# Will this change to a Trainium2 kernel pass its check?

The kernel runs 4 model parts in a row (deberta, fastc, griffin, zamba) on the 8 cores of one Trainium2 chip. It is written with Tile and Bass and kept as a source tree under src/, which a build step joins into one file. The check builds it, runs it in the instruction-level simulator with the race detector on, and compares the outputs with a reference. The source before the change passes.

## The change

~~~diff
--- a/src/common/fold.py
+++ b/src/common/fold.py
@@ -1,6 +1,6 @@
 from src.common.kit import BF, F32
 from src.common.taps import diagonals
-BANKS = (5, 6)
+BANKS = (4, 5)
 def gains(k, name, n, col):
     diag = k.sb(name, [128, n, 128], BF)
     diagonals(k, diag[:], 128, col)
--- a/src/common/softmax.py
+++ b/src/common/softmax.py
@@ -33,7 +33,7 @@
         del jobs[:per_step]
 def scores(k, banks, u):
     ps, q, key = banks.take([128, 1024], F32), u.q(), u.key()
-    warm.on(k, ps[:, :512], 1)
+    warm.on(k, ps[:, :512], 2)
     for lo, hi in ((0, 512), (512, KEYS)):
         k.nc.tensor.matmul(ps[:, lo:hi], lhsT=q, rhs=key[:, lo:hi], start=True, stop=True)
     return ps[:, :KEYS]
--- a/src/fastc/plan.py
+++ b/src/fastc/plan.py
@@ -54,5 +54,5 @@
         Load("f_qkv", [128, KD, c], pieces, "d.end", "f.qkv"), whole("f_wo", [64, 8, D], wo, "d.end", "f.out"),
         whole("f_pw1", [128, KD, 1024], tiles("w_pw1"), "d.end", "f.conv"), whole("f_pw2", [128, KD, D], tiles("w_pw2"), "d.end", "f.conv"),
     ]
-    return ffn(1, "d.out", "f.ffn1") + mid + ffn(2, "d.end", "f.ffn2")
+    return ffn(1, "d.out", "f.ffn1") + mid + ffn(2, "f.qkv", "f.ffn2")
 
--- a/src/schedule.py
+++ b/src/schedule.py
@@ -47,20 +47,20 @@
     d_output.run(k)
     d_mlp.run(k, lambda: f_inputs.build(k))
     z_inputs.patterns(k)
-def build_later_layers(k):
-    g_inputs.build(k)
+def before_griffin(k):
+    k.idle(4)
     z_inputs.build(k)
 def fastc(k):
     y0 = export.rows(k, 0, 96, 768)
     f_qkv.expect(k, y0)
-    f_ffn.first(k, lambda: build_later_layers(k))
+    f_ffn.first(k, lambda: g_inputs.build(k))
     f_qkv.run(k)
     f_attention.run(k)
     export.store(k, 0, y0)
     f_output.run(k)
     f_conv.run(k)
     g_inputs.fold_weights(k)
-    f_ffn.second(k, lambda: k.idle(4))
+    f_ffn.second(k, lambda: before_griffin(k))
     g_inproj.expect(k)
     f_tail.run(k)
 def griffin(k):
@@ -94,6 +94,7 @@
     z_inproj.project(k)
     z_inproj.residual(k)
     z_inproj.convolution(k)
+    z_ssd.prepare(k)
     g_mlp.finish(k, 1)
     k.window.deliver(g_mlp.rows(k)[:])
     k.idle(8)
@@ -102,7 +103,8 @@
     z_ssd.run(k)
     z_output.residual_rows(k)
     z_output.squares(k)
-    z_output.project(k)
+    for t in range(2):
+        z_output.project(k, t)
     z_output.norm_factors(k)
     k.open(*y3)
     for t in range(2):
--- a/src/zamba/output.py
+++ b/src/zamba/output.py
@@ -5,7 +5,8 @@
 from src.zamba.config import D, EPS, HEADS, INNER, TOKENS
 TT, OWN, N = TOKENS // 128, D // 8, 512
 def expect(k, root):
-    k.open(root, got=k.sb("z_got", [128, 8, TT * OWN])[:], ss=k.sb("zo_ss8", [8, TOKENS], F32)[:])
+    k.t["z_gots"] = [k.sb("z_got", [128, 8, OWN]) for _ in range(TT)]
+    k.open(root, **{f"got{t}": got[:] for t, got in enumerate(k["z_gots"])}, ss=k.sb("zo_ss8", [8, TOKENS], F32)[:])
 def residual_rows(k):
     ps, x = k.ps(6, [128, TT, OWN], BF), k.sb("z_xrows", [128, TT, OWN])
     for t in range(TT):
@@ -14,21 +15,19 @@
     k.nc.vector.tensor_copy(out=x[:], in_=ps[:])
 def squares(k):
     k.window.post("ss", rms.own_squares(k, "zo", 6, [m[:] for m in k["z_mgs"]])[:], repeat="R p t -> S (R p) t")
-def project(k):
+def project(k, t):
     nc, mo = k.nc, k["z_mo"]
-    banks, part = Banks(k, [0, 1, 2, 3]), k.sb("z_part", [128, 8, TT, OWN])
+    banks, part = Banks(k, [0, 1, 2, 3]), k.sb("z_part", [128, 8, OWN])
     for c in range(D // N):
-        w = k.stream.get(f"z_wo{c // 2}")
-        for t in range(TT):
-            ps = banks.take([128, N], F32)
-            for h in range(HEADS):
-                nc.tensor.matmul(ps[:], lhsT=mo[:, h, t * 128 : (t + 1) * 128], rhs=w[:, h, c % 2 * N : (c % 2 + 1) * N], start=h == 0, stop=h == HEADS - 1)
-            out, src = part[:, 2 * c : 2 * c + 2, t, :], ps[:].rearrange("p (s f) -> p s f", s=2)
-            if t:
-                nc.scalar.copy(out=out, in_=src)
-            else:
-                nc.vector.tensor_copy(out=out, in_=src)
-    k.window.post("got", part[:].rearrange("p s t f -> p (s t f)"), rearrange="R p (S n) -> S p R n")
+        w, ps = k.stream.get(f"z_wo{c // 2}"), banks.take([128, N], F32)
+        for h in range(HEADS):
+            nc.tensor.matmul(ps[:], lhsT=mo[:, h, t * 128 : (t + 1) * 128], rhs=w[:, h, c % 2 * N : (c % 2 + 1) * N], start=h == 0, stop=h == HEADS - 1)
+        out, src = part[:, 2 * c : 2 * c + 2, :], ps[:].rearrange("p (s f) -> p s f", s=2)
+        if c % 2:
+            nc.scalar.copy(out=out, in_=src)
+        else:
+            nc.vector.tensor_copy(out=out, in_=src)
+    k.window.post(f"got{t}", part[:], rearrange="R p S f -> S p R f")
 def norm_factors(k):
     ps, r = k.ps(7, [128, TT], F32), k.sb("z_rstd", [128, TT], F32)
     for t in range(TT):
@@ -37,7 +36,7 @@
     k.nc.gpsimd.tensor_tensor(out=r[:], in0=r[:], in1=k["neghalf"][:].broadcast_to([128, TT]), op=ALU.pow)
 def finish(k, t):
     ps, out = k.ps(t, [128, OWN], F32), k.sb("y3", [128, OWN])
-    add_up(k, ps[:], k["z_got"][:, :, t * OWN : (t + 1) * OWN])
+    add_up(k, ps[:], k["z_gots"][t])
     k.nc.vector.scalar_tensor_tensor(out=out[:], in0=ps[:], scalar=k["z_rstd"][:, t : t + 1], in1=k["z_xrows"][:, t, :], op0=ALU.mult, op1=ALU.add)
     return out
 
--- a/src/zamba/plan.py
+++ b/src/zamba/plan.py
@@ -8,16 +8,16 @@
 def spans():
     s = Span
     out = [
-        s("z_h", KB * ROW, "g.in", "z.ssd"), s("z_ss8", 2 * ROW, "g.in", "z.proj"), s("z_x", 2 * ROW, "z.proj", "z.out"), s("z_wf", KB * COLS * 2, "g.in", "z.ssd"), s("z_gains", 2 * KB * 256, "f.ffn1", "z.ssd"),
-        s("z_diag", TAPS * TILES * 256, "f.ffn1", "z.conv"), s("z_mask", 384 * 2, "d.end", "z.ssd"), s("z_sel", HEADS * 512, "d.end", "z.ssd"), s("z_one", 4 * TOKENS, "d.end", "z.ssd"),
-        s("z_negA", 4, "f.ffn1", "z.ssd"), s("z_skip", 4 * HEADS, "f.ffn1", "z.ssd"), s("z_skip16", 2 * HEADS, "d.in", "f.ffn1"),
+        s("z_h", KB * ROW, "g.in", "z.ssd"), s("z_ss8", 2 * ROW, "g.in", "z.proj"), s("z_x", 2 * ROW, "z.proj", "z.out"), s("z_wf", KB * COLS * 2, "g.in", "z.ssd"), s("z_gains", 2 * KB * 256, "f.ffn2", "z.ssd"),
+        s("z_diag", TAPS * TILES * 256, "f.ffn2", "z.conv"), s("z_mask", 384 * 2, "d.end", "z.ssd"), s("z_sel", HEADS * 512, "d.end", "z.ssd"), s("z_one", 4 * TOKENS, "d.end", "z.ssd"),
+        s("z_negA", 4, "f.ffn2", "z.ssd"), s("z_skip", 4 * HEADS, "f.ffn2", "z.ssd"), s("z_skip16", 2 * HEADS, "d.in", "f.ffn2"),
         s("z_gz", HEADS * ROW, "z.conv", "z.ssd"), s("z_t", 2 * ROW, "z.conv", copies=3), s("z_u", TILES * (TOKENS + PAD + 1) * 2, "z.proj", "z.conv"),
-        s("z_uc", TILES * ROW, "z.conv", "z.ssd"), s("z_dt", 2 * ROW, "z.proj", "z.ssd", copies=3), s("z_run", 64, "z.ssd"),
+        s("z_uc", TILES * ROW, "z.conv", "z.ssd"), s("z_dt", 2 * ROW, "z.proj", "z.ssd", copies=3), s("z_run", 64, "z.conv", "z.ssd"),
         s("z_G", 384 * 2, "z.ssd"), s("z_fade", 384 * 2, "z.ssd", copies=4), s("z_link", 384 * 2, "z.ssd", copies=2),
         s("z_vd", 2 * HEADS * 256, "z.ssd"), s("z_mg", 2 * ROW, "z.ssd", copies=8), s("z_mo", HEADS * ROW, "z.ssd", "z.out"),
-        s("z_part", FT * ROW, "z.out"), s("z_xrows", 2 * ROW, "z.ssd", "z.end"), s("z_rstd", 8, "z.out", "z.end"), s("y3", ROW, "z.end", copies=2), s("z_got", 16 * ROW, "z.proj", "z.end"), s("zo_ss8", 2 * ROW, "z.proj", "z.end"),
+        s("z_part", FT // 2 * ROW, "z.out", copies=2), s("z_xrows", 2 * ROW, "z.ssd", "z.end"), s("z_rstd", 8, "z.out", "z.end"), s("y3", ROW, "z.end", copies=2), s("z_got", 8 * ROW, "z.proj", "z.end", copies=2), s("zo_ss8", 2 * ROW, "z.proj", "z.end"),
     ]
-    out += Columns.spans("z_cols", 16 + TAPS * TILES + HEADS + 2, "d.in", "f.ffn1", "z.end")
+    out += Columns.spans("z_cols", 16 + TAPS * TILES + HEADS + 2, "d.in", "f.ffn2", "z.end")
     return out + rms.spans("z", TOKENS, "g.end", "z.ssd") + rms.spans("zo", TOKENS, "z.ssd", "z.end")
 def columns(k):
     def v(name):
--- a/src/zamba/ssd.py
+++ b/src/zamba/ssd.py
@@ -4,7 +4,7 @@
 BLOCKS = ((0, 0, 256), (1, 256, 128))
 def token_columns(k):
     dt, run = k["z_dts"]
-    ps, cols = k.ps(6, [128, 2, 2 * HEADS], F32), k.sb("z_run", [128, 2, 2 * HEADS], F32)
+    ps, cols = k.ps(3, [128, 2, 2 * HEADS], F32), k.sb("z_run", [128, 2, 2 * HEADS], F32)
     for b in range(2):
         for i, t in enumerate((run, dt)):
             k.nc.tensor.transpose(ps[:, b, i * HEADS : (i + 1) * HEADS], t[:, b * 128 : (b + 1) * 128], k["ident32"][:HEADS, :HEADS])
@@ -20,23 +20,27 @@
         for h in range(HEADS):
             k.nc.vector.tensor_scalar(out=vd[:, b, h, :], in0=ps[:, h, :], scalar1=cols[:, b, HEADS + h : HEADS + h + 1], scalar2=None, op0=ALU.mult)
     return vd
-def fades(k, cols):
-    nc, banks, out = k.nc, Banks(k, [0, 1]), []
-    run = k["z_dts"][1]
-    for h in range(HEADS):
-        ps, fade = banks.take([128, 384], F32), k.sb("z_fade", [128, 384])
+def prepare(k):
+    nc, run = k.nc, k["z_dts"][1]
+    k.t["z_cols3"], k.t["z_spreads"] = token_columns(k), []
+    for h, bank in enumerate((0, 1, 6, 7)):
+        ps = k.ps(bank, [128, 384], F32)
         for b, lo, n in BLOCKS:
             nc.tensor.matmul(ps[:, lo : lo + n], lhsT=k["z_sel"][:, h, :], rhs=run[:, TOKENS - n :], start=b == 0, stop=False, skip_group_check=True)
         nc.tensor.matmul(ps[:], lhsT=k["ident"][:], rhs=k["z_mask"][:], start=False, stop=True, skip_group_check=True)
+        k["z_spreads"].append(ps)
+def fades(k, cols):
+    out = []
+    for h, ps in enumerate(k["z_spreads"]):
+        fade = k.sb("z_fade", [128, 384])
         for b, lo, n in BLOCKS:
-            nc.scalar.activation(out=fade[:, lo : lo + n], in_=ps[:, lo : lo + n], func=AF.Exp, bias=cols[:, b, h : h + 1], scale=1.0)
+            k.nc.scalar.activation(out=fade[:, lo : lo + n], in_=ps[:, lo : lo + n], func=AF.Exp, bias=cols[:, b, h : h + 1], scale=1.0)
         out.append(fade)
     return out
 def run(k):
-    nc, uc = k.nc, k["z_uc"]
-    cols = token_columns(k)
+    nc, uc, cols = k.nc, k["z_uc"], k["z_cols3"]
     put, get = uc[:, HEADS, :], uc[:, HEADS + 1, :]
-    ps, G = k.ps(7, [128, 384], F32), k.sb("z_G", [128, 384])
+    ps, G = k.ps(2, [128, 384], F32), k.sb("z_G", [128, 384])
     for b, lo, n in BLOCKS:
         nc.tensor.matmul(ps[:, lo : lo + n], lhsT=put[:, b * 128 : (b + 1) * 128], rhs=get[:, TOKENS - n :], start=True, stop=True)
     nc.vector.tensor_copy(out=G[:], in_=ps[:])
~~~

## Review

No result is on hand yet; the change moves fold banks, plan phases, the zamba ssd PSUM banks and the output project posts. What is the order of phases around the changed calls?

~~~text
$ cat -n src/schedule.py | sed -n '1,80p'
1	from contextlib import ExitStack
2	from src.common import consts, export, mlp, warm
3	from src.common.arena import Arena
4	from src.common.kit import AF, ALU, Kit, ds
5	from src.common.stream import Stream
6	from src.deberta import attention as d_attention
7	from src.deberta import inputs as d_inputs
8	from src.deberta import mlp as d_mlp
9	from src.deberta import output as d_output
10	from src.deberta import plan as d_plan
11	from src.deberta import qkv as d_qkv
12	from src.deberta.config import STAGES as D_STAGES
13	from src.fastc import attention as f_attention
14	from src.fastc import conv as f_conv
15	from src.fastc import ffn as f_ffn
16	from src.fastc import inputs as f_inputs
17	from src.fastc import output as f_output
18	from src.fastc import plan as f_plan
19	from src.fastc import qkv as f_qkv
20	from src.fastc import tail as f_tail
21	from src.fastc.config import STAGES as F_STAGES
22	from src.griffin import channels as g_channels
23	from src.griffin import inproj as g_inproj
24	from src.griffin import inputs as g_inputs
25	from src.griffin import mlp as g_mlp
26	from src.griffin import output as g_output
27	from src.griffin import plan as g_plan
28	from src.griffin import recurrent as g_recurrent
29	from src.griffin.config import STAGES as G_STAGES
30	from src.zamba import inproj as z_inproj
31	from src.zamba import inputs as z_inputs
32	from src.zamba import output as z_output
33	from src.zamba import plan as z_plan
34	from src.zamba import ssd as z_ssd
35	from src.zamba.config import STAGES as Z_STAGES
36	STAGES = D_STAGES + F_STAGES + G_STAGES + Z_STAGES
37	def load_inputs(k):
38	    d_inputs.load(k)
39	    f_inputs.load(k)
40	    g_inputs.load(k)
41	    z_inputs.load(k)
42	def deberta(k):
43	    d_inputs.turn_x(k)
44	    d_qkv.first(k)
45	    d_attention.run(k)
46	    f_inputs.patterns(k)
47	    d_output.run(k)
48	    d_mlp.run(k, lambda: f_inputs.build(k))
49	    z_inputs.patterns(k)
50	def build_later_layers(k):
51	    g_inputs.build(k)
52	    z_inputs.build(k)
53	def fastc(k):
54	    y0 = export.rows(k, 0, 96, 768)
55	    f_qkv.expect(k, y0)
56	    f_ffn.first(k, lambda: build_later_layers(k))
57	    f_qkv.run(k)
58	    f_attention.run(k)
59	    export.store(k, 0, y0)
60	    f_output.run(k)
61	    f_conv.run(k)
62	    g_inputs.fold_weights(k)
63	    f_ffn.second(k, lambda: k.idle(4))
64	    g_inproj.expect(k)
65	    f_tail.run(k)
66	def griffin(k):
67	    y1 = export.rows(k, 1, 96, 512)
68	    z_inputs.fold_weights(k)
69	    g_inproj.gather(k)
70	    g_channels.expect(k, y1, **z_inproj.destinations(k))
71	    g_inproj.prepare(k)
72	    k.idle(6)
73	    parts = [g_inproj.project(k, half) for half in range(2)]
74	    k.window.deliver(k["y1"][:])
75	    k.table(AF.Exp)
76	    k.idle(4)
77	    sums = [g_recurrent.gates(k, half, banks) for half, banks in enumerate(((0, 1, 2), (3, 4, 7)))]
78	    for half in range(2):
79	        g_recurrent.scan(k, half, sums[half], *parts[half])
80	    for half in range(2):
~~~

Lines 42 to 80 of schedule.py gave the order up to griffin, with fold_weights in two places, but not its end. What follows line 80: the zamba order and the setup of arena and stream?

~~~text
$ cat -n src/schedule.py | sed -n '80,128p'
80	    for half in range(2):
81	        g_output.project(k, half)
82	        k.idle(2)
83	    export.store(k, 1, y1)
84	    g_mlp.down(k, 0, g_mlp.hidden(k, 0))
85	def zamba(k):
86	    y2, y3 = export.columns(k, 2, 4, 128), [export.tile(k, 3, t, 256) for t in range(2)]
87	    hid = g_mlp.hidden(k, 1)
88	    g_mlp.finish(k, 0)
89	    z_inproj.gather(k)
90	    g_mlp.down(k, 1, hid)
91	    z_inproj.norm_factor(k)
92	    k.idle(len(k.jobs) - 8)
93	    z_output.expect(k, y2)
94	    z_inproj.project(k)
95	    z_inproj.residual(k)
96	    z_inproj.convolution(k)
97	    g_mlp.finish(k, 1)
98	    k.window.deliver(g_mlp.rows(k)[:])
99	    k.idle(8)
100	    z_inproj.gate(k)
101	    export.store(k, 2, y2)
102	    z_ssd.run(k)
103	    z_output.residual_rows(k)
104	    z_output.squares(k)
105	    z_output.project(k)
106	    z_output.norm_factors(k)
107	    k.open(*y3)
108	    for t in range(2):
109	        k.window.deliver(z_output.finish(k, t)[:], t)
110	    k.window.close()
111	    for t in range(2):
112	        export.store(k, 3, y3[t], 128 * t)
113	def run(tc, ins, outs):
114	    k = Kit(tc, ins, outs)
115	    k.add, k.ds = ALU.add, ds
116	    with ExitStack() as stack:
117	        spans = consts.spans(STAGES[0], STAGES[-1]) + warm.spans(STAGES[0], STAGES[-1]) + mlp.spans("d.mlp", "f.ffn2") + d_plan.spans() + f_plan.spans() + g_plan.spans() + z_plan.spans()
118	        loads = d_plan.loads(k.ins) + f_plan.loads(k.ins) + g_plan.loads(k.ins) + z_plan.loads(k)
119	        k.arena = Arena(tc, stack, spans + [load.span() for load in loads], STAGES)
120	        k.stream = Stream(k, loads)
121	        stack.enter_context(tc.manual_schedule())
122	        consts.build(k)
123	        warm.build(k)
124	        load_inputs(k)
125	        deberta(k)
126	        fastc(k)
127	        griffin(k)
128	        zamba(k)
~~~

How does the arena place a span, what does it do with phases and copies, and how does it bind PSUM banks?

~~~text
$ cat -n src/common/arena.py | sed -n '1,64p'
1	import random
2	from concourse import bass
3	SBUF_BYTES = 192 * 1024
4	BANK_BYTES = 2048
5	BANKS = 8
6	ALIGN = 32
7	TRIES = 400
8	class Span:
9	    def __init__(self, name, nbytes, first, last=None, copies=1):
10	        self.name, self.first, self.last, self.copies = name, first, last or first, copies
11	        self.nbytes = -(-nbytes // ALIGN) * ALIGN
12	def lay_out(spans, stages):
13	    at = {s: i for i, s in enumerate(stages)}
14	    named = {}
15	    for s in spans:
16	        one = named.setdefault(s.name, (s.nbytes, s.copies, []))
17	        assert one[:2] == (s.nbytes, s.copies) and at[s.first] <= at[s.last], s.name
18	        one[2].append((at[s.first], at[s.last]))
19	    def size(item):
20	        return item[1][0] * item[1][1]
21	    def life(item):
22	        return sum(b - a + 1 for a, b in item[1][2])
23	    seed = random.Random(1)
24	    for _ in range(TRIES):
25	        by_size, by_life, noise = seed.uniform(0.5, 2.5), seed.uniform(0, 3), seed.uniform(0, 1)
26	        order = sorted(named.items(), key=lambda x: -(size(x) ** by_size) * life(x) ** by_life * seed.uniform(1 - noise / 2, 1 + noise))
27	        plan, peak = place(order)
28	        if peak <= SBUF_BYTES:
29	            return plan
30	    raise AssertionError("no plan fits")
31	def place(items):
32	    placed, plan = [], {}
33	    for name, (nbytes, copies, lives) in items:
34	        size = nbytes * copies
35	        busy = sorted((o, o + n) for o, n, other in placed if any(x <= b and a <= y for a, b in lives for x, y in other))
36	        off = 0
37	        for lo, hi in busy:
38	            if off + size <= lo:
39	                break
40	            off = max(off, hi)
41	        placed.append((off, size, lives))
42	        plan[name] = (off, nbytes, copies)
43	    return plan, max(o + n for o, n, _ in placed)
44	class Arena:
45	    def __init__(self, tc, stack, spans, stages):
46	        self.plan = lay_out(spans, stages)
47	        self.turn = {}
48	        self.sbuf = stack.enter_context(tc.tile_pool(name="arena", bufs=1))
49	        self.psum = stack.enter_context(tc.tile_pool(name="banks", bufs=1, space=bass.MemoryType.PSUM))
50	    def sb(self, name, shape, dtype):
51	        off, nbytes, copies = self.plan[name]
52	        i = self.turn.get(name, 0)
53	        self.turn[name] = i + 1
54	        return self.sbuf.tile(shape, dtype, name=f"{name}_{i}", tag=f"{name}_{i}", offset=off + nbytes * (i % copies))
55	    def ps(self, bank, shape, dtype):
56	        i = self.turn["bank"] = self.turn.get("bank", 0) + 1
57	        return self.psum.tile(shape, dtype, name=f"ps{i}", tag=f"ps{i}", offset=bank * BANK_BYTES)
58	class Banks:
59	    def __init__(self, kit, banks, width=1):
60	        self.kit, self.banks, self.width, self.i = kit, banks, width, 0
61	    def take(self, shape, dtype):
62	        bank = self.banks[self.i % len(self.banks)]
63	        self.i += 1
64	        return self.kit.ps(bank, shape, dtype)
~~~

Arena lines 12 to 63 showed spans placed by stage lifetime with up to 400 random tries, and PSUM bound by bank offset; schedule lines 96 to 109 showed prepare would precede g_mlp.finish(k, 1). What does ssd.py do in full, with which banks and tiles?

~~~text
$ cat -n src/zamba/ssd.py | sed -n '1,57p'
1	from src.common.arena import Banks
2	from src.common.kit import AF, ALU, BF, F32
3	from src.zamba.config import HEADS, HD, TOKENS
4	BLOCKS = ((0, 0, 256), (1, 256, 128))
5	def token_columns(k):
6	    dt, run = k["z_dts"]
7	    ps, cols = k.ps(6, [128, 2, 2 * HEADS], F32), k.sb("z_run", [128, 2, 2 * HEADS], F32)
8	    for b in range(2):
9	        for i, t in enumerate((run, dt)):
10	            k.nc.tensor.transpose(ps[:, b, i * HEADS : (i + 1) * HEADS], t[:, b * 128 : (b + 1) * 128], k["ident32"][:HEADS, :HEADS])
11	    k.nc.vector.tensor_scalar(out=cols[:, :, :HEADS], in0=ps[:, :, :HEADS], scalar1=-1.0, scalar2=None, op0=ALU.mult)
12	    k.nc.vector.tensor_copy(out=cols[:, :, HEADS:], in_=ps[:, :, HEADS:])
13	    return cols
14	def scaled_values(k, cols):
15	    banks, vd = Banks(k, [4, 5]), k.sb("z_vd", [128, 2, HEADS, HD])
16	    for b in range(2):
17	        ps = banks.take([128, HEADS, HD], BF)
18	        for h in range(HEADS):
19	            k.nc.tensor.transpose(ps[:, h, :], k["z_uc"][:, h, b * 128 : (b + 1) * 128], k["ident"][:])
20	        for h in range(HEADS):
21	            k.nc.vector.tensor_scalar(out=vd[:, b, h, :], in0=ps[:, h, :], scalar1=cols[:, b, HEADS + h : HEADS + h + 1], scalar2=None, op0=ALU.mult)
22	    return vd
23	def fades(k, cols):
24	    nc, banks, out = k.nc, Banks(k, [0, 1]), []
25	    run = k["z_dts"][1]
26	    for h in range(HEADS):
27	        ps, fade = banks.take([128, 384], F32), k.sb("z_fade", [128, 384])
28	        for b, lo, n in BLOCKS:
29	            nc.tensor.matmul(ps[:, lo : lo + n], lhsT=k["z_sel"][:, h, :], rhs=run[:, TOKENS - n :], start=b == 0, stop=False, skip_group_check=True)
30	        nc.tensor.matmul(ps[:], lhsT=k["ident"][:], rhs=k["z_mask"][:], start=False, stop=True, skip_group_check=True)
31	        for b, lo, n in BLOCKS:
32	            nc.scalar.activation(out=fade[:, lo : lo + n], in_=ps[:, lo : lo + n], func=AF.Exp, bias=cols[:, b, h : h + 1], scale=1.0)
33	        out.append(fade)
34	    return out
35	def run(k):
36	    nc, uc = k.nc, k["z_uc"]
37	    cols = token_columns(k)
38	    put, get = uc[:, HEADS, :], uc[:, HEADS + 1, :]
39	    ps, G = k.ps(7, [128, 384], F32), k.sb("z_G", [128, 384])
40	    for b, lo, n in BLOCKS:
41	        nc.tensor.matmul(ps[:, lo : lo + n], lhsT=put[:, b * 128 : (b + 1) * 128], rhs=get[:, TOKENS - n :], start=True, stop=True)
42	    nc.vector.tensor_copy(out=G[:], in_=ps[:])
43	    vd = scaled_values(k, cols)
44	    fade = fades(k, cols)
45	    mixes = Banks(k, [2, 3])
46	    k.t["z_mgs"], mo = [], k.sb("z_mo", [128, HEADS, TOKENS])
47	    for h in range(HEADS):
48	        link = k.sb("z_link", [128, 384])
49	        nc.vector.tensor_tensor(out=link[:], in0=fade[h][:], in1=G[:], op=ALU.mult)
50	        ps = mixes.take([128, TOKENS], F32)
51	        for b, lo, n in BLOCKS:
52	            nc.tensor.matmul(ps[:, TOKENS - n :], lhsT=vd[:, b, h, :], rhs=link[:, lo : lo + n], start=b == 0, stop=b == 1)
53	        t, mg = k.sb("z_mg", [128, TOKENS], F32), k.sb("z_mg", [128, TOKENS], F32)
54	        nc.vector.scalar_tensor_tensor(out=t[:], in0=uc[:, h, :], scalar=k["z_skip"][:, h : h + 1], in1=ps[:], op0=ALU.mult, op1=ALU.add)
55	        nc.vector.tensor_tensor(out=mg[:], in0=t[:], in1=k["z_gz"][:, h, :], op=ALU.mult)
56	        nc.scalar.activation(out=mo[:, h, :], in_=mg[:], func=AF.Copy, scale=k["z_cols_"].at("g_o", h))
57	        k["z_mgs"].append(mg)
~~~

prepare would sit between convolution and gate. Which banks and tiles do z_inproj.convolution, residual, project and gate take, and where is z_dt written?

~~~text
$ cat -n src/zamba/inproj.py | sed -n '1,48p'
1	from src.common import rms
2	from src.common.arena import Banks
3	from src.common.kit import AF, ALU, F32, ds
4	from src.common.matmul import accumulate
5	from src.common.taps import convolve
6	from src.zamba.config import BLOCK, CH, EPS, HEADS, KB, PAD, STATE, TILES, TOKENS
7	def destinations(k):
8	    return {"z_h": k.sb("z_h", [128, KB, TOKENS])[:], "z_ss": k.sb("z_ss8", [8, TOKENS], F32)[:]}
9	def gather(k):
10	    own = k["y2T"][:, :TOKENS]
11	    k.window.post("z_h", own, repeat="R p t -> S p R t")
12	    k.window.post("z_ss", rms.own_squares(k, "z", 7, [own])[:], repeat="R p t -> S (R p) t")
13	def norm_factor(k):
14	    return rms.spread(k, "z", 6, k["z_ss8"], BLOCK, EPS)
15	def residual(k):
16	    k.nc.vector.tensor_copy(out=k.sb("z_x", [128, 2, TOKENS])[:], in_=k["z_h"][:, ds((k.rank("vector") % 4) * 2, 2), :])
17	def product(k, bank, at, n):
18	    ps = bank.take([128, TOKENS], F32)
19	    accumulate(k.nc, ps[:n], [(k["z_wf"][:, f, at : at + n], k["z_h"][:, f, :]) for f in range(KB)])
20	    return ps
21	def project(k):
22	    nc, rb, banks = k.nc, k["z_rb"], Banks(k, [0, 1, 2, 3])
23	    u = k.sb("z_u", [128, TILES, TOKENS + PAD + 1])
24	    nc.vector.memset(u[:, :, :PAD], 0.0)
25	    steps(k, product(k, banks, 2 * CH + 2 * STATE, HEADS), rb)
26	    for i in range(TILES):
27	        nc.vector.tensor_tensor(out=u[:, i, PAD : PAD + TOKENS], in0=product(k, banks, CH + i * 128, 128)[:], in1=rb[:], op=ALU.mult)
28	def gate(k):
29	    nc, gz, banks = k.nc, k.sb("z_gz", [128, HEADS, TOKENS]), Banks(k, [2, 3])
30	    for i in range(HEADS):
31	        t = k.sb("z_t", [128, TOKENS], F32)
32	        nc.vector.tensor_tensor(out=t[:], in0=product(k, banks, i * 128, 128)[:], in1=k["z_rb"][:], op=ALU.mult)
33	        nc.scalar.activation(out=gz[:, i, :], in_=t[:], func=AF.Silu)
34	def steps(k, ps, rb):
35	    nc, cols = k.nc, k["z_cols_"]
36	    dt, da, run = (k.sb("z_dt", [HEADS, TOKENS], F32) for _ in range(3))
37	    nc.vector.tensor_tensor(out=da[:], in0=ps[:HEADS], in1=rb[:HEADS], op=ALU.mult)
38	    nc.scalar.activation(out=dt[:], in_=da[:], func=AF.Softplus, bias=cols.at("dt_bias"), scale=1.0)
39	    nc.vector.tensor_scalar(out=da[:], in0=dt[:], scalar1=k["z_negA"][:], scalar2=None, op0=ALU.mult)
40	    nc.vector.tensor_tensor_scan(out=run[:], data0=k["z_one"][:], data1=da[:], initial=0.0, op0=ALU.mult, op1=ALU.add)
41	    k.t["z_dts"] = (dt, run)
42	def convolution(k):
43	    nc, u, uc = k.nc, k["z_u"], k.sb("z_uc", [128, TILES, TOKENS])
44	    banks = Banks(k, [4, 5])
45	    for i in range(TILES):
46	        ps = banks.take([128, TOKENS], F32)
47	        convolve(k, ps[:], k["z_diag"][:, i], u[:, i], TOKENS)
48	        nc.scalar.activation(out=uc[:, i, :], in_=ps[:], func=AF.Silu)
~~~

g_mlp.finish(k, 1) would run after prepare takes banks 0, 1, 3, 6 and 7. Which banks do hidden, down, finish and rows in griffin/mlp.py take?

~~~text
$ cat -n src/griffin/mlp.py | sed -n '1,47p'
1	from src.common import rms
2	from src.common.arena import Banks
3	from src.common.kit import AF, ALU, BF, F32
4	from src.common.matmul import accumulate
5	from src.common.reduce import add_up
6	from src.griffin.config import D, EPS, HALF, HID, KD, MH, TOKENS
7	def hidden(k, half):
8	    nc, w, hall, ss8 = k.nc, k.stream.get("g_gu"), k[f"g_hall{half}"], k[f"g_ss{half}"]
9	    banks = Banks(k, [0, 1, 2, 3])
10	    hid = k.sb("g_hid", [128, MH, HALF])
11	    def product(at):
12	        ps = banks.take([128, HALF], F32)
13	        accumulate(nc, ps[:], [(w[:, f, at : at + 128], hall[:, f, :]) for f in range(KD)])
14	        return ps
15	    rb = None
16	    for m in range(MH):
17	        gate, up = product(m * 128), product(HID + m * 128)
18	        rb = rb or rms.spread(k, "g", 7, ss8, D, EPS)
19	        t, gl, glr = (k.sb(name, [128, HALF], F32) for name in ("g_t", "g_gl", "g_glr"))
20	        nc.vector.tensor_tensor(out=t[:], in0=gate[:], in1=rb[:], op=ALU.mult)
21	        nc.scalar.activation(out=gl[:], in_=t[:], func=AF.Gelu_apprx_tanh)
22	        nc.gpsimd.tensor_tensor(out=glr[:], in0=gl[:], in1=rb[:], op=ALU.mult)
23	        nc.vector.tensor_tensor(out=hid[:, m, :], in0=up[:], in1=glr[:], op=ALU.mult)
24	    return hid
25	def down(k, half, hid):
26	    nc, w = k.nc, k.stream.get("g_down")
27	    banks, part = Banks(k, [4, 5, 6, 7]), k.sb("g_part", [128, KD, HALF])
28	    for f in range(KD):
29	        ps = banks.take([128, HALF], F32)
30	        accumulate(nc, ps[:], [(w[:, m, f * 128 : (f + 1) * 128], hid[:, m, :]) for m in range(MH)])
31	        if f % 2:
32	            nc.scalar.copy(out=part[:, f, :], in_=ps[:])
33	        else:
34	            nc.vector.tensor_copy(out=part[:, f, :], in_=ps[:])
35	    k.window.post(f"got{half}", part[:], rearrange="R p S t -> S p R t")
36	def finish(k, half):
37	    here = slice(half * HALF, (half + 1) * HALF)
38	    y2T = k["y2T"] if half else k.sb("y2T", [128, TOKENS])
39	    ps = k.ps(3, [128, HALF], F32)
40	    add_up(k, ps[:], k[f"g_got{half}"])
41	    k.nc.vector.tensor_tensor(out=y2T[:, here], in0=ps[:], in1=k["g_x1"][:, here], op=ALU.add)
42	def rows(k):
43	    ps, out = k.ps(6, [128, 4, 128], BF), k.sb("g_rows", [128, 4, 128])
44	    for a in range(4):
45	        k.nc.tensor.transpose(ps[:, a, :], k["y2T"][:, a * 128 : (a + 1) * 128], k["ident"][:])
46	    k.nc.vector.tensor_copy(out=out[:], in_=ps[:])
47	    return out
~~~

The change edits fold.py; fold BANKS would become 4 and 5. How do the jobs in fold.py take BANKS, diag and weights?

~~~text
$ cat -n src/common/fold.py | sed -n '1,17p'
1	from src.common.kit import BF, F32
2	from src.common.taps import diagonals
3	BANKS = (5, 6)
4	def gains(k, name, n, col):
5	    diag = k.sb(name, [128, n, 128], BF)
6	    diagonals(k, diag[:], 128, col)
7	def jobs(k, out, raw, diag, n_k):
8	    def one(kt):
9	        w, n = raw(), out.shape[2]
10	        ps = k.ps(BANKS[kt % 2], [128, 512], F32)
11	        for i, part in enumerate((kt, n_k + kt)):
12	            k.nc.tensor.matmul(ps[:, :n], lhsT=k[diag][:, part, :], rhs=w[:, part, :], start=i == 0, stop=i == 1)
13	        if kt % 2:
14	            k.nc.scalar.copy(out=out[:, kt, :], in_=ps[:, :n])
15	        else:
16	            k.nc.vector.tensor_copy(out=out[:, kt, :], in_=ps[:, :n])
17	    return [lambda kt=kt: one(kt) for kt in range(n_k)]
~~~

Hazards: the bank 6 spread is held from prepare to fades while g_mlp.rows line 43 takes bank 6, and the folds take banks 4 and 5; rows and prepare share bank 6 at offset 6 * BANK_BYTES. What do the docs say of a tile at an offset, its release, and a tile used after its memory is taken again?

~~~text
$ grep -rnE 'release|overlap|deadlock|offset=' docs
(library or docs, not printed)
~~~

The grep pointed to the page 02-tile.md in docs/trainium-docs/programming-models, lines 29 to 54, where tile placement by offset is described. What happens there to a tile that is read after an overlapping tile has been written?

~~~text
$ cat -n docs/trainium-docs/programming-models/02-tile.md | sed -n '22,90p'
(library or docs, not printed)
~~~

Page 02-tile.md line 48 showed that a tile's first write waits for the last use of earlier tiles on its bytes. With manual_schedule, is each engine's order the program order, and how is a cycle reported?

~~~text
$ grep -rnE 'manual_schedule|Deadlock detected' docs
(library or docs, not printed)
~~~

The grep pointed to 02-tile.md lines 184 to 206: in a manual_schedule region without engines=, every engine follows the written order, and a slot that is freed only by something later on the waiting instruction's own engine is reported as Deadlock detected. What else does the page say of written order and the slot cycle?

~~~text
$ cat -n docs/trainium-docs/programming-models/02-tile.md | sed -n '182,210p'
(library or docs, not printed)
~~~

prepare holds four spreads in banks 0, 1, 6 and 7, and by 02-tile.md line 206 the compile stops when the slot an instruction waits for is freed only by something written later on its own engine. The new bank 6 wait in g_mlp.rows weighs most. Does the check on the changed kernel report this cycle?

## Verdict

1. The change calls z_ssd.prepare after z_inproj.convolution (schedule.py line 96) and before g_mlp.finish(k, 1) and g_mlp.rows (lines 97 and 98). It leaves spreads in banks 0, 1, 6 and 7 until fades reads them in z_ssd.run (line 102).
2. griffin/mlp.py line 43 still takes bank 6 for rows. Before, bank 6 was taken in token_columns only in z_ssd.run, after rows was copied out.
3. Tile makes a first write wait for the last use of earlier tiles on its bytes. So the rows transposes on tensor (line 45) wait for the Exp of head 2 on scalar in fades.
4. The schedule is manual, so each engine keeps the written order. On scalar that Exp stands behind the Silu of gate (zamba/inproj.py line 33). The Silu needs the vector multiply at line 32, which needs gate's product on tensor, written after the rows transposes. The cycle closes: tensor waits for scalar, scalar for vector, vector for tensor.
5. Bank 3 in prepare is drained by vector before finish line 39 reuses it. The fold banks 4 and 5 miss the spreads.
6. Still open: SBUF layout, the second warm matmul, and the split got posts. They weigh less than the certain cycle. Likely the build reports the deadlock.

Forecast: deadlock.

## The check

~~~text
tile_stack_deberta_fastc_griffin_zamba.py: 50 modules, 1727 lines
E   concourse.bass_interp.DeadlockException: Deadlock detected!
E   Tile ps242_4199 (needed by I-4201, InstMatmult from src/griffin/mlp.py:45) is waiting for a slot of tag 'ps242' (without tag= or offset=, a tile's tag is its name) of pool 'banks' (bufs=1); live tiles on the bytes of that tag's free slots: ps239_4181.
E   If tiles on the same bytes must be live at the same time, give one of them other bytes, for example with offset= or a larger ring window.
Core 0 deadlocked waiting for tile slot ps242_4199 (space=PSUM, bytes=262144, tag=Some("ps242_banks_100")) in I-4201
(cores stuck: [0]; every core's waits and its program are in check.log)
1 failed
~~~

## Finding the cause

The check reported a deadlock at griffin/mlp.py line 45, with tile ps242 waiting on live ps239 in pool banks. Before a bank is chosen, does the griffin projection hold any of banks 4 or 5 across the idle folds?

~~~text
$ cat -n src/griffin/inproj.py | sed -n '14,50p'
14	    rstd = norms.rstd_of(k, ss[:OWN, 0:1], OWN, EPS, 1.0 / BLOCK)
15	    yn = k.sb("g_yn", [OWN, BLOCK])
16	    nc.vector.tensor_scalar(out=yn[:], in0=y1[:], scalar1=rstd, scalar2=None, op0=ALU.mult)
17	    ynT, y1T = k.sb("g_ynT", [128, KB, OWN]), k.sb("g_y1T", [128, 2, KB, OWN])
18	    banks = Banks(k, [4, 5])
19	    norms.turn(k, banks, yn[:], KB, lambda f, ps: nc.vector.tensor_copy(out=ynT[:, f, :], in_=ps))
20	    k.window.post("h", ynT[:], repeat="R p k t -> S p k (R t)")
21	    norms.turn(k, banks, y1[:], KB, lambda f, ps: nc.vector.tensor_copy(out=y1T[:, 0, f, :], in_=ps))
22	    nc.vector.tensor_copy(out=y1T[:, 1], in_=y1T[:, 0])
23	    k.window.post("x", y1T[:].rearrange("p c f t -> p (c f) t"), rearrange="R p S t -> S p (R t)")
24	def prepare(k):
25	    k.t["g_us"] = [k.sb("g_u", [128, TOKENS + PAD]) for _ in range(2)]
26	    for t in k["g_us"]:
27	        k.nc.vector.memset(t[:, :PAD], 0.0)
28	def project(k, half):
29	    nc, cols, wf, h, u = k.nc, k["g_cols_"], k["g_wf"], k["g_h"], k["g_us"]
30	    banks, first = Banks(k, [0, 1, 2, 3]), half * HALF
31	    def product(at, n):
32	        ps = banks.take([128, HALF], F32)
33	        accumulate(nc, ps[:n], [(wf[:, f, at : at + n], h[:, f, first : first + HALF]) for f in range(KB)])
34	        return ps
35	    here = slice(PAD + first, PAD + first + HALF)
36	    side, uc = ([k.sb(name, [128, HALF]) for _ in range(2)] for name in ("g_side", "g_uc"))
37	    pu = product(MAIN, MAIN)
38	    nc.vector.tensor_scalar(out=u[0][:, here], in0=pu[:], scalar1=cols.at("b_u"), scalar2=None, op0=ALU.add)
39	    pe = product(2 * MAIN, 2 * EXT)
40	    nc.scalar.add(out=u[1][:EXT, here], in_=pe[EXT : 2 * EXT], add=cols.at("yu_e", part=slice(EXT, 2 * EXT)))
41	    py = product(0, MAIN)
42	    conv = Banks(k, [4, 5])
43	    for i, (diag, n, post) in enumerate((("g_diag", MAIN, channels.post_main), ("g_diag_e", EXT, channels.post_extra))):
44	        ps = conv.take([128, HALF], F32)
45	        convolve(k, ps[:n], k[diag][:], u[i][:n, first : first + HALF + PAD], HALF)
46	        nc.vector.tensor_copy(out=uc[i][:n], in_=ps[:n])
47	        post(k, "u", half, uc[i])
48	    nc.scalar.activation(out=side[0][:], in_=py[:], func=AF.Gelu_apprx_tanh, bias=cols.at("b_y"), scale=1.0)
49	    nc.scalar.activation(out=side[1][:EXT], in_=pe[:EXT], func=AF.Gelu_apprx_tanh, bias=cols.at("yu_e", part=slice(0, EXT)), scale=1.0)
50	    return uc, side
~~~

In the griffin projection the two convolution sums in banks 4 and 5 are copied out by vector (griffin/inproj.py line 46); schedule.py line 77 gives gates banks 0, 1, 2 and 3, 4, 7. When do gates and scan let go of those banks?

~~~text
$ cat -n src/griffin/recurrent.py | sed -n '1,49p'
1	from src.common.kit import AF, ALU, F32
2	from src.common.matmul import accumulate
3	from src.griffin import channels
4	from src.griffin.config import EXT, HALF, KR, MAIN
5	TINY = 1e-30
6	def gates(k, half, banks):
7	    w, every, out = k.stream.get("g_ri"), k[f"g_u{half}"], []
8	    for (at, n), bank in zip(((0, MAIN), (2 * MAIN, 2 * EXT), (MAIN, MAIN)), banks):
9	        ps = k.ps(bank, [128, HALF], F32)
10	        accumulate(k.nc, ps[:n], [(w[:, c, at : at + n], every[:, c, :]) for c in range(KR)])
11	        out.append(ps)
12	    return out
13	def decay(k, sums):
14	    act, hb, hc = k.nc.scalar.activation, k["g_hb"], k["g_hc"]
15	    thr, thi, keep = ([k.sb("g_" + n, [128, HALF], F32) for _ in range(2)] for n in ("thr", "thi", "keep"))
16	    r, extra, i = sums
17	    e, f = slice(0, EXT), slice(EXT, 2 * EXT)
18	    act(out=thr[0][:], in_=r[:], func=AF.Tanh, bias=hb[:, 0:1], scale=0.5)
19	    act(out=keep[0][:], in_=thr[0][:], func=AF.Exp, bias=hc[:, 0:1], scale=hc[:, 0:1])
20	    act(out=thr[1][e], in_=extra[e], func=AF.Tanh, bias=hb[e, 2:3], scale=0.5)
21	    act(out=keep[1][e], in_=thr[1][e], func=AF.Exp, bias=hc[e, 1:2], scale=hc[e, 1:2])
22	    act(out=thi[1][e], in_=extra[f], func=AF.Tanh, bias=hb[f, 2:3], scale=0.5)
23	    act(out=thi[0][:], in_=i[:], func=AF.Tanh, bias=hb[:, 1:2], scale=0.5)
24	    return keep, thi
25	def scan(k, half, sums, ucs, sides):
26	    nc, dve, pool = k.nc, k.nc.vector, k.nc.gpsimd
27	    part = (MAIN, EXT)
28	    keep, thi = decay(k, sums)
29	    q, iu, trail = ([k.sb("g_" + x, [128, HALF], F32) for _ in part] for x in ("q", "iu", "trail"))
30	    dve.scalar_tensor_tensor(out=q[0][:], in0=keep[0][:], scalar=-0.25, in1=keep[0][:], op0=ALU.mult, op1=ALU.mult)
31	    dve.tensor_scalar(out=q[0][:], in0=q[0][:], scalar1=0.25, scalar2=TINY, op0=ALU.add, op1=ALU.max)
32	    e = slice(0, EXT)
33	    pool.tensor_tensor(out=q[1][e], in0=keep[1][e], in1=keep[1][e], op=ALU.mult)
34	    pool.tensor_scalar(out=q[1][e], in0=q[1][e], scalar1=-0.25, scalar2=0.25, op0=ALU.mult, op1=ALU.add)
35	    pool.tensor_scalar(out=q[1][e], in0=q[1][e], scalar1=1.0, scalar2=TINY, op0=ALU.min, op1=ALU.max)
36	    for i, n in enumerate(part):
37	        nc.scalar.activation(out=q[i][:n], in_=q[i][:n], func=AF.Sqrt)
38	    dve.scalar_tensor_tensor(out=iu[0][:], in0=thi[0][:], scalar=1.0, in1=ucs[0][:], op0=ALU.add, op1=ALU.mult)
39	    pool.tensor_scalar(out=iu[1][e], in0=thi[1][e], scalar1=1.0, scalar2=1.0, op0=ALU.add, op1=ALU.mult)
40	    pool.tensor_tensor(out=iu[1][e], in0=iu[1][e], in1=ucs[1][e], op=ALU.mult)
41	    dve.tensor_tensor(out=iu[0][:], in0=iu[0][:], in1=q[0][:], op=ALU.mult)
42	    pool.tensor_tensor(out=iu[1][e], in0=iu[1][e], in1=q[1][e], op=ALU.mult)
43	    for i, (n, post) in enumerate(zip(part, (channels.post_main, channels.post_extra))):
44	        start = k["g_trails"][i][:n, HALF - 1 :] if half else 0.0
45	        dve.tensor_tensor_scan(out=trail[i][:n], data0=keep[i][:n], data1=iu[i][:n], initial=start, op0=ALU.mult, op1=ALU.add)
46	        ts = k.sb("g_ts", [128, HALF])
47	        dve.tensor_tensor(out=ts[:n], in0=trail[i][:n], in1=sides[i][:n], op=ALU.mult)
48	        post(k, "t", half, ts)
49	    k.t["g_trails"] = trail
~~~

In the recurrent code gates takes one bank for each of its three sums, and decay reads them with Tanh on scalar (lines 18 to 23); bank 2 is a candidate for rows, with zamba project, gate and run near it. Which lines in src/zamba of the changed source now take which banks?

~~~text
$ grep -rnE 'k\.ps\(|Banks\(|\.take\(|z_spreads|rms\.|bank in' src/zamba
src/zamba/output.py:11:    ps, x = k.ps(6, [128, TT, OWN], BF), k.sb("z_xrows", [128, TT, OWN])
src/zamba/output.py:17:    k.window.post("ss", rms.own_squares(k, "zo", 6, [m[:] for m in k["z_mgs"]])[:], repeat="R p t -> S (R p) t")
src/zamba/output.py:20:    banks, part = Banks(k, [0, 1, 2, 3]), k.sb("z_part", [128, 8, OWN])
src/zamba/output.py:22:        w, ps = k.stream.get(f"z_wo{c // 2}"), banks.take([128, N], F32)
src/zamba/output.py:32:    ps, r = k.ps(7, [128, TT], F32), k.sb("z_rstd", [128, TT], F32)
src/zamba/output.py:38:    ps, out = k.ps(t, [128, OWN], F32), k.sb("y3", [128, OWN])
src/zamba/inproj.py:12:    k.window.post("z_ss", rms.own_squares(k, "z", 7, [own])[:], repeat="R p t -> S (R p) t")
src/zamba/inproj.py:14:    return rms.spread(k, "z", 6, k["z_ss8"], BLOCK, EPS)
src/zamba/inproj.py:18:    ps = bank.take([128, TOKENS], F32)
src/zamba/inproj.py:22:    nc, rb, banks = k.nc, k["z_rb"], Banks(k, [0, 1, 2, 3])
src/zamba/inproj.py:29:    nc, gz, banks = k.nc, k.sb("z_gz", [128, HEADS, TOKENS]), Banks(k, [2, 3])
src/zamba/inproj.py:44:    banks = Banks(k, [4, 5])
src/zamba/inproj.py:46:        ps = banks.take([128, TOKENS], F32)
src/zamba/plan.py:21:    return out + rms.spans("z", TOKENS, "g.end", "z.ssd") + rms.spans("zo", TOKENS, "z.ssd", "z.end")
src/zamba/ssd.py:7:    ps, cols = k.ps(3, [128, 2, 2 * HEADS], F32), k.sb("z_run", [128, 2, 2 * HEADS], F32)
src/zamba/ssd.py:15:    banks, vd = Banks(k, [4, 5]), k.sb("z_vd", [128, 2, HEADS, HD])
src/zamba/ssd.py:17:        ps = banks.take([128, HEADS, HD], BF)
src/zamba/ssd.py:25:    k.t["z_cols3"], k.t["z_spreads"] = token_columns(k), []
src/zamba/ssd.py:26:    for h, bank in enumerate((0, 1, 6, 7)):
src/zamba/ssd.py:27:        ps = k.ps(bank, [128, 384], F32)
src/zamba/ssd.py:31:        k["z_spreads"].append(ps)
src/zamba/ssd.py:34:    for h, ps in enumerate(k["z_spreads"]):
src/zamba/ssd.py:43:    ps, G = k.ps(2, [128, 384], F32), k.sb("z_G", [128, 384])
src/zamba/ssd.py:49:    mixes = Banks(k, [2, 3])
src/zamba/ssd.py:54:        ps = mixes.take([128, TOKENS], F32)
~~~

The zamba list shows bank 2 among the banks of project and gate in inproj.py, of ssd.py lines 43 and 49, and of output.py line 20; the log of the check names ps242 and ps239. Which lines of check.log give the tiles ps239 and ps242?

~~~text
$ grep -rnE 'ps239|ps242' check.log
6184:Core 0 deadlocked waiting for tile slot ps242_4199 (space=PSUM, bytes=262144, tag=Some("ps242_banks_100")) in instruction I-4201
12660:E   Tile ps242_4199 (needed by I-4201, InstMatmult from src/griffin/mlp.py:45) is waiting for a slot of tag 'ps242' (without tag= or offset=, a tile's tag is its name) of pool 'banks' (bufs=1); live tiles on the bytes of that tag's free slots: ps239_4181.
~~~

The log showed ps242 waiting on ps239; bank 2 is drained before rows. What are FF and KF, which decide how many fastc loads follow the new mark?

~~~text
$ cat -n src/fastc/config.py | sed -n '1,8p'
1	TOKENS, D, FF, HEADS, HD = 768, 512, 2048, 8, 64
2	OWN, EDGE, TAPS = 96, 4, 9
3	WIN = OWN + 2 * EDGE
4	KD, KF = D // 128, FF // 128
5	EPS = 1e-5
6	STAGES = ["f.ffn1", "f.qkv", "f.attn", "f.out", "f.conv", "f.ffn2", "f.end"]
7	ALL = ("core_a", "core_b", "hbm")
8	SPEC = {f"fastc_{m}": (None, ALL) for m in ("w_q", "w_k", "w_v")} | {f"fastc_{b}": (ALL,) for b in ("b_q", "b_k", "b_v")}
~~~

In fastc/config.py D is 512, FF is 2048 and KF is FF // 128, so 16; the rows tile needs bytes in one bank only. Which lines in src/ call rows or read g_rows, so that a move of its bank touches no other code?

~~~text
$ grep -rnE 'rows\(k|g_rows' src
src/griffin/mlp.py:42:def rows(k):
src/griffin/mlp.py:43:    ps, out = k.ps(6, [128, 4, 128], BF), k.sb("g_rows", [128, 4, 128])
src/griffin/plan.py:20:        s("g_hid", MH * HROW, "g.mlp", "g.end", copies=2), s("g_part", KD * HROW, "g.down", "z.in", copies=2), s("y2T", ROW, "g.end", "z.out"), s("g_rows", ROW, "z.conv", "z.out"),
src/schedule.py:54:    y0 = export.rows(k, 0, 96, 768)
src/schedule.py:67:    y1 = export.rows(k, 1, 96, 512)
src/schedule.py:99:    k.window.deliver(g_mlp.rows(k)[:])
src/schedule.py:104:    z_output.residual_rows(k)
src/common/export.py:3:def rows(k, index, n, f):
src/zamba/output.py:10:def residual_rows(k):
~~~

FF is 2048, so plan.py gives ffn(2) two up and two down loads, and the grep showed g_mlp.rows called at schedule.py line 99. Bank 2 is drained by vector in z_inproj.project and is taken next by gate. Does rows in bank 2 let the check pass?

The message names tile ps242, first written by the transpose at griffin/mlp.py line 45, waiting for the bytes of live tile ps239. rows takes bank 6 at line 43. The change's new prepare in zamba/ssd.py, lines 26 to 31, keeps the spread of head 2 in bank 6 until fades reads it with Exp on scalar in z_ssd.run. prepare is written before rows, so the transpose on tensor waits for that Exp. On scalar, the Exp follows gate's Silu, which needs vector's multiply and so gate's product on tensor, written after the transpose. The engines keep the written order, so the waits form a cycle. The change's call of prepare ahead of g_mlp.finish set it off; before it, bank 6 was free at rows.

~~~diff
--- a/src/griffin/mlp.py
+++ b/src/griffin/mlp.py
@@ -40,7 +40,7 @@
     add_up(k, ps[:], k[f"g_got{half}"])
     k.nc.vector.tensor_tensor(out=y2T[:, here], in0=ps[:], in1=k["g_x1"][:, here], op=ALU.add)
 def rows(k):
-    ps, out = k.ps(6, [128, 4, 128], BF), k.sb("g_rows", [128, 4, 128])
+    ps, out = k.ps(2, [128, 4, 128], BF), k.sb("g_rows", [128, 4, 128])
     for a in range(4):
         k.nc.tensor.transpose(ps[:, a, :], k["y2T"][:, a * 128 : (a + 1) * 128], k["ident"][:])
     k.nc.vector.tensor_copy(out=out[:], in_=ps[:])
~~~

The build likely gets past the transposes of rows, because bank 2 holds only products that vector has read by then, and gate takes the bank after the copy of rows. The check likely passes.

~~~text
tile_stack_deberta_fastc_griffin_zamba.py: 50 modules, 1727 lines
Relative error of output 0 in the simulator: 3.490e-03
Relative error of output 1 in the simulator: 4.742e-03
Relative error of output 2 in the simulator: 7.241e-03
Relative error of output 3 in the simulator: 8.332e-03
1 passed
~~~

## Why

The change writes z_ssd.prepare before g_mlp.rows, and prepare leaves the spread of head 2 in bank 6 for fades, which runs in z_ssd.run. At griffin/mlp.py line 43, rows took bank 6 too, so its transpose at line 45 (tile ps242) waited for live tile ps239, and Tile's scheduler refused the build. By take order, ps239 is that spread. Moving rows alone to bank 2 let the check pass, which bears out the bank clash. The message names the slot wait; the rest of the cycle, from fades' Exp through gate's Silu and multiply to gate's product on tensor, comes from the written order and was not isolated.

In these runs, rows failed in a bank with an earlier tile read, as written, after gate, and held where its bank's earlier tiles are read before rows.

Read before the verdict: src/schedule.py:1-80, src/schedule.py:80-128, src/common/arena.py:1-64, src/zamba/ssd.py:1-57, src/zamba/inproj.py:1-48, src/griffin/mlp.py:1-47, src/common/fold.py:1-17, docs/trainium-docs/programming-models/02-tile.md:22-90, docs/trainium-docs/programming-models/02-tile.md:182-210.
